# Will this change to a Trainium2 kernel pass its check?

The kernel runs 3 model parts in a row (pe, gru, lumina) on the 8 cores of one Trainium2 chip. It is written with Tile and Bass and kept as a source tree under src/, which a build step joins into one file. The check builds it, runs it in the instruction-level simulator with the race detector on, and compares the outputs with a reference. The source before the change passes.

## The change

~~~diff
--- a/src/lumina/load.py
+++ b/src/lumina/load.py
@@ -1,8 +1,9 @@
 from src.common import rope
 from src.lumina import config as c
+def cond(nc, t, ins, stream):
+    return {"cond": stream.load(nc.scalar, t["lvrow"][:, :], ins["lumina_cond"][0, :].rearrange("(c p) -> c p", p=128))}
 def modulation(nc, t, ins, stream):
-    sp = nc.sync
-    k = {"cond": stream.load(sp, t["lvrow"][:, :], ins["lumina_cond"][0, :].rearrange("(c p) -> c p", p=128))}
+    sp, k = nc.sync, {}
     k["b_mod"] = [stream.load(sp, t["bmod"][32 * n : 32 * n + 1, :], ins["lumina_b_mod"][c.W * n : c.W * n + c.W].partition_broadcast(1)) for n in range(3)]
     k["w_mod"] = [w_mod(nc, t, ins, stream, m) for m in range(2)]
     return k
--- a/src/lumina/mod.py
+++ b/src/lumina/mod.py
@@ -6,18 +6,15 @@
 ALU = mybir.AluOpType
 def turn_cond(nc, a, t, k, s, stream, tk):
     stream.need(nc.tensor, tk["cond"])
-    s.ct.up(nc.tensor.transpose(a.bank_bf(6, 12), t["lvrow"][:, :], k.ident[0:12, 0:12]))
+    s.qt.up(nc.tensor.transpose(a.bank_bf(6, 12), t["lvrow"][:, :], k.ident[0:12, 0:12]))
+def silu(nc, a, t, s):
+    s.qt.wait(nc.scalar, 1)
+    s.qs.up(nc.scalar.activation(t["condb"][:, :], a.bank_bf(6, 12), AF.Silu))
 def product(nc, a, t, s, stream, tk, chunks):
-    s.cs.wait(nc.tensor, 1)
     for ch in chunks:
         stream.need(nc.tensor, tk["w_mod"][ch // 4])
         for n in range(3):
             last = nc.tensor.matmul(a.bank(7, c.W, rows=slice(32 * n, 32 * n + 1)), lhsT=t["condb"][:, ch : ch + 1], rhs=t["w_mod"][:, ch, c.W * n : c.W * n + c.W], start=ch == 0, stop=False)
-    if ch == c.K - 1:
-        s.md.up(last)
-def silu(nc, a, t, s):
-    s.ct.wait(nc.scalar, 1)
-    s.cs.up(nc.scalar.activation(t["condb"][:, :], a.bank_bf(6, 12), AF.Silu))
 def bias(nc, a, t, s, stream, tk):
     for n in range(3):
         row = slice(32 * n, 32 * n + 1)
--- a/src/pe/attention.py
+++ b/src/pe/attention.py
@@ -1,5 +1,6 @@
 from concourse import mybir
 from src.common import attend
+from src.common.warm import warm
 from src.pe import config as c
 AF = mybir.ActivationFunctionType
 ALU = mybir.AluOpType
@@ -87,9 +88,11 @@
     v = nc.vector
     s.fm.wait(v, 5)
     s.fm.up(v.tensor_reduce(out=t["fm"][:, 5:6], in_=t["fm"][:, 0:5], axis=AX.X, op=ALU.min))
+    warm(nc, a, t, 5)
     s.fm.wait(nc.tensor, 6)
     s.ex.wait(nc.tensor, PER * len(BLOCKS))
     s.fl.up(nc.tensor.matmul(a.bank(0, 128, rows=slice(0, 1)), lhsT=t["fm"][:, 5:6], rhs=k.ident32[:, :], start=True, stop=True))
+    warm(nc, a, t, 4)
 def report(nc, a, t, s):
     v = nc.vector
     s.fl.wait(v, 1)
--- a/src/pe/back.py
+++ b/src/pe/back.py
@@ -5,41 +5,41 @@
 from src.pe import ln_m, load, proj
 def section(tc, a, t, k, ins, stream, tk):
     nc = tc.nc
-    s = Sems(tc, "pb", own="h2 mv fin", pe="vt ct md mb pj fm tr", act="vec cs", dve="pp px xa st ag fi fo hr", pool="ve rs")
+    s = Sems(tc, "pb", own="h2 mv fin", pe="vt mb pj fm tr", act="vec xc", dve="pp st ag fi fo hr", pool="ve rs")
     done = {}
     a.used.clear()
     with tc.tile_critical(name="pe_back", done=done):
-        mod.turn_cond(nc, a, t, k, s, stream, tk)
-        ln_m.vectors(nc, a, t, k, s, stream, tk)
         mod.product(nc, a, t, s, stream, tk, range(12))
         mod.bias(nc, a, t, s, stream, tk)
-        warm(nc, a, t, 8, 6)
-        proj.project(nc, a, t, s, "g")
+        ln_m.vectors(nc, a, t, k, s, stream, tk)
+        proj.seed(nc, a, t, k, s)
         proj.project(nc, a, t, s, "e")
-        warm(nc, a, t, 8, 6)
+        proj.project(nc, a, t, s, "g", 0)
         ln_m.fold_mix(nc, a, t, k, s)
+        proj.project(nc, a, t, s, "g", 1)
+        ln_m.transpose(nc, a, t, k, s, "e")
+        warm(nc, a, t, 7, 6)
         ln_m.transpose(nc, a, t, k, s, "g")
-        warm(nc, a, t, 5, 6)
-        ln_m.transpose(nc, a, t, k, s, "e")
-        mod.silu(nc, a, t, s)
+        warm(nc, a, t, 4, 6)
         ln_m.store_vectors(nc, a, t, s)
         mod.store(nc, a, t, s)
-        for own in "ge":
+        proj.keep(nc, a, t, s, "e")
+        for n in range(2):
+            proj.keep(nc, a, t, s, "g", n)
+        for own in "eg":
             ln_m.store(nc, a, t, s, nc.scalar, own)
         proj.prepare(nc, t, s, stream, tk)
-        for n in range(2):
-            proj.add(nc, a, t, s, "g", n)
-            ln_m.stats(nc, t, s, "g", n)
+        ln_m.stats(nc, a, t, s, "e")
+        ln_m.aggregate(nc, t, s, "e")
+        ln_m.stats(nc, a, t, s, "g", 0)
+        ln_m.fold_out(nc, a, t, s)
+        ln_m.normalize(nc, t, s, "e")
+        ln_m.stats(nc, a, t, s, "g", 1)
         ln_m.aggregate(nc, t, s, "g")
-        proj.add(nc, a, t, s, "e")
-        ln_m.stats(nc, t, s, "e")
-        ln_m.aggregate(nc, t, s, "e")
+        ln_m.store(nc, a, t, s, nc.vector, "e")
         ln_m.normalize(nc, t, s, "g")
-        ln_m.fold_out(nc, a, t, s)
         ln_m.store(nc, a, t, s, nc.vector, "g")
-        ln_m.normalize(nc, t, s, "e")
-        ln_m.store(nc, a, t, s, nc.vector, "e")
-        for own in "ge":
+        for own in "eg":
             ln_m.rstd(nc, t, k, s, own)
         s.pj.wait(nc.sync, 1)
         tk["w_down"] = load.down(nc, t, ins, stream, 0) + tk["w_down"]
--- a/src/pe/front.py
+++ b/src/pe/front.py
@@ -1,9 +1,10 @@
 from src.common.sems import Sems, close
 from src.common.warm import warm
 from src.lumina import load as l_load
+from src.lumina import mod
 from src.pe import attention, attention_true_max, ln_a, load, proj, qkv
 from src.pe import config as c
-PE = """H12 T0 H3 T1 H2 B K0 T2 Q0 V0 T3 V1 x0 y0 c0 c1 c2 T4 c3 c4 c5 T5 H2 K1 Q1 T6 k0 q0 T7 k1 V2 x1 T8 q1 y1 V3 T9
+PE = """H6 M H6 T0 H3 T1 H2 B K0 T2 Q0 V0 T3 V1 x0 y0 c0 c1 c2 T4 c3 c4 c5 T5 H2 K1 Q1 T6 k0 q0 T7 k1 V2 x1 T8 q1 y1 V3 T9
         h3 K2 x2 k2 H12"""
 ACT = "T0 W T1 B K0 T2 Q0 D0 V0 T3 V1 D1 c0 c1 c2 T4 y0 c3 c4 c5 T5 K1 Q1 T6 T7 V2 T8 y1 V3 T9 K2"
 DVE = """S0 G0 S1 N0 G1 A W S2 N1 G2 S3 N2 G3 S4 N3 G4 F0 x0 y0 S5 N4 G5 X0 S6 N5 G6 S7 N6 G7 S8 N7 G8 S9 N8 G9 F1 x1 y1
@@ -16,11 +17,13 @@
         yield step[0], int(step[1:] or 0)
 def section(tc, a, t, k, ins, stream):
     nc, tk = tc.nc, {}
-    s = Sems(tc, "pf", own="ws fg fin", pe="bm tr ct pj rt nr pv st2 po fl", act="be ht cd cs qb nq vv ex ln",
+    s = Sems(tc, "pf", own="ws fg fin", pe="bm tr ct pj rt nr pv st2 po fl qt", act="be ht cd cs qb nq vv ex ln qs",
              dve="fr vec st ag hr t1 qc ro sq nk kb cl fm rc nd", pool="ve rs wo")
     def pe(order):
         for op, i in steps(order):
-            if op == "T":
+            if op == "M":
+                mod.turn_cond(nc, a, t, k, s, stream, tk)
+            elif op == "T":
                 ln_a.transpose(nc, a, t, k, s, i)
             elif op == "B":
                 ln_a.biases(nc, a, t, s, stream, tk)
@@ -84,13 +87,15 @@
     a.used.clear()
     attention_true_max.expect_to_skip(tc)
     with tc.tile_critical(name="pe_front", done=done):
+        tk.update(l_load.cond(nc, t, ins, stream))
         tk.update(load.first(nc, t, ins, stream))
-        nc.scalar.preload_act_table_set("natural_log_exp_and_others")
         tk.update(load.second(nc, t, s, ins, stream, tk))
         tk.update(l_load.modulation(nc, t, ins, stream))
         for i in range(c.TILES):
             ln_a.rstd(nc, t, k, s, i)
         pe(PE)
+        mod.silu(nc, a, t, s)
+        nc.scalar.preload_act_table_set("natural_log_exp_and_others")
         act(ACT)
         dve(DVE)
         attention.programs(nc, a, t, k, s, late)
--- a/src/pe/ln_m.py
+++ b/src/pe/ln_m.py
@@ -1,10 +1,11 @@
 from concourse import mybir
 from src.common import norm
 from src.pe import config as c
-from src.pe.proj import OWN, bc
+from src.pe.proj import OWN, READY, bc, place
 AF = mybir.ActivationFunctionType
 ALU = mybir.AluOpType
 SLOT = {"g": 10, "e": 11}
+ORDER = {"e": 1, "g": 2}
 def vectors(nc, a, t, k, s, stream, tk):
     for ticket in tk["vec"]:
         stream.need(nc.tensor, ticket)
@@ -16,16 +17,16 @@
     return t["mv"][0 : OWN[own], SLOT[own], :]
 def rs(t, own):
     return t["rs"][0 : OWN[own], SLOT[own] : SLOT[own] + 1]
-def stats(nc, t, s, own, n=0):
-    s.xa.wait(nc.vector, n + 1 if own == "g" else 3)
+def stats(nc, a, t, s, own, n=0):
+    s.pj.wait(nc.vector, READY[own, n])
     raw = t["raw"][0 : OWN[own], SLOT[own] - 10, 6 * n : 6 * n + 6]
-    s.st.up(nc.vector.bn_stats(out=raw, in_=t["xb_" + own][:, 512 * n : 512 * n + 512]))
+    s.st.up(nc.vector.bn_stats(out=raw, in_=place(a, own, n)))
 def aggregate(nc, t, s, own):
     parts = 2 if own == "g" else 1
-    s.st.wait(nc.vector, 2 if own == "g" else 3)
+    s.st.wait(nc.vector, READY[own, parts - 1])
     s.ag.up(nc.vector.bn_aggr(out=mv(t, own), in_=t["raw"][0 : OWN[own], SLOT[own] - 10, 0 : 6 * parts]))
     if own == "e":
-        s.ag.wait(nc.vector, 2)
+        s.ag.wait(nc.vector, 1)
         s.fi.up(norm.fold_in(nc, mv(t, "e")))
 def fold_mix(nc, a, t, k, s):
     s.fi.wait(nc.tensor, 1)
@@ -38,24 +39,24 @@
     s.fo.up(norm.fold_out(nc, mv(t, "e")))
 def rstd(nc, t, k, s, own):
     if own == "g":
-        s.ag.wait(nc.gpsimd, 1)
+        s.ag.wait(nc.gpsimd, 2)
     else:
         s.fo.wait(nc.gpsimd, 2)
     s.rs.up(norm.rstd(nc, mv(t, own)[:, 1:2], rs(t, own), k.mhalf[0 : OWN[own], 0:1], c.EPS, s.ve, 1.0 if own == "g" else -1.0))
 def normalize(nc, t, s, own):
-    s.rs.wait(nc.vector, 1 if own == "g" else 2)
+    s.rs.wait(nc.vector, ORDER[own])
+    s.xc.wait(nc.vector, 1 if own == "e" else 3)
     s.hr.up(norm.normalize(nc, t["h2_" + own][:, :], t["xb_" + own][:, :], mv(t, own)[:, 0:1], rs(t, own)))
 def transpose(nc, a, t, k, s, own):
     h = t["h2_" + own]
+    s.hr.wait(nc.tensor, ORDER[own])
     if own == "g":
-        s.hr.wait(nc.tensor, 1)
         for ch in range(c.K):
             ps = a.bank_bf(4 + ch // 5, 96, at=128 * (ch % 5))
             last = nc.tensor.transpose(ps, h[:, 128 * ch : 128 * ch + 128], k.ident[0:96, 0:96])
             if ch in (4, 7):
                 s.tr.up(last)
     else:
-        s.hr.wait(nc.tensor, 2)
         s.fo.wait(nc.tensor, 1)
         for j in range(4):
             last = nc.tensor.transpose(a.bank_bf(3 - j // 2, 128, at=128 * (j % 2)), h[:, 128 * j : 128 * j + 128], k.ident)
@@ -70,18 +71,17 @@
 def store(nc, a, t, s, eng, own):
     on_act = eng is nc.scalar
     s.vec.wait(eng, 1)
+    s.tr.wait(eng, 2 * ORDER[own] if on_act else 2 * ORDER[own] - 1)
     if own == "g":
-        s.tr.wait(eng, 2 if on_act else 1)
         for ch in range(5, 8) if on_act else range(5):
             scale(nc, t, s, eng, ch, t["h2T"][:, ch, 0:96], a.bank_bf(4 + ch // 5, 96, at=128 * (ch % 5)))
     else:
-        s.tr.wait(eng, 4 if on_act else 3)
         for j in range(2, 4) if on_act else range(2):
             for f in range(2):
                 scale(nc, t, s, eng, 4 * f + j, t["h2T"][:, 4 * f + j, 96:160], a.bank_bf(3 - j // 2, 64, at=128 * (j % 2) + 64 * f))
 def prepare(nc, t, s):
     for own in "ge":
-        s.bb.up(nc.vector.tensor_tensor(out=t["bb_" + own][:, :], in0=bc(t, own, 2), in1=bc(t, own, 3), op=ALU.mult))
+        s.bb.up(nc.vector.tensor_tensor(out=t["bb_" + own][:, :], in0=bc(t, own, "ls_m"), in1=bc(t, own, "b_down"), op=ALU.mult))
 def residual(nc, t, s):
     s.bb.wait(nc.vector, 2)
     for own in "ge":
--- a/src/pe/load.py
+++ b/src/pe/load.py
@@ -2,7 +2,7 @@
 from src.common import rope
 from src.pe import config as c
 VECS = (("pe_g_m", 0, 8), ("pe_b_m", 8, 8), ("pe_b_up", 16, 32))
-BC = ("pe_ls_a", "pe_b_o", "pe_ls_m", "pe_b_down")
+BC = ("pe_ls_a", "pe_ls_m", "pe_b_down")
 def first(nc, t, ins, stream):
     k = {"w": [], "cs": []}
     sp, pool = nc.sync, nc.gpsimd
@@ -34,12 +34,13 @@
     k["w_o"] = [stream.load(nc.sync, t["w_o"][:, 4 * m : 4 * m + 4, :], w_o[:, 4 * m : 4 * m + 4, :]) for m in range(2)]
     for half in range(2):
         k["w_up", half] = [stream.load(nc.sync, t[f"w_up{half}"][:, 2 * m : 2 * m + 2, :], w_up[:, 2 * m : 2 * m + 2, 2048 * half : 2048 * half + 2048]) for m in range(4)]
+    k["b_o"] = stream.load(nc.sync, t["b_o"][:, :], ins["pe_b_o"][:].partition_broadcast(1))
     k["bc"] = [stream.load(nc.sync, t["bc_g"][:, j, :], ins[name][:].partition_broadcast(128)) for j, name in enumerate(BC)]
     k["bc_e"] = []
     for n in range(2):
         for ticket in k["bc"]:
             stream.need(nc.sync, ticket)
-        k["bc_e"].append(stream.load(nc.sync, t["bc_e"][64 * n : 64 * n + 64, :, :], t["bc_g"][64 * n : 64 * n + 64, :, 512 * n : 512 * n + 512]))
+        k["bc_e"].append(stream.load(nc.sync, t["bc_e"][64 * n : 64 * n + 64, :, :], t["bc_g"][64 * n : 64 * n + 64, 1:3, 512 * n : 512 * n + 512]))
     s.hr.wait(nc.sync, c.TILES)
     return k
 def down(nc, t, ins, stream, part):
--- a/src/pe/mlp.py
+++ b/src/pe/mlp.py
@@ -37,7 +37,7 @@
         s.dn.wait(nc.vector, n + 1)
         s.xm.wait(nc.vector, 2)
     tmp = t["bb_" + own][:, cols]
-    s.fy.up(nc.vector.tensor_tensor(out=tmp, in0=a.bank(2 + n if own == "g" else 6, rows=rows), in1=bc(t, own, 2)[:, cols], op=ALU.mult))
+    s.fy.up(nc.vector.tensor_tensor(out=tmp, in0=a.bank(2 + n if own == "g" else 6, rows=rows), in1=bc(t, own, "ls_m")[:, cols], op=ALU.mult))
     s.fy.wait(nc.vector, s.fy.count())
     s.y.up(nc.vector.tensor_tensor(out=t["y_" + own][:, cols], in0=t["xb_" + own][:, cols], in1=tmp, op=ALU.add))
 
--- a/src/pe/plan.py
+++ b/src/pe/plan.py
@@ -46,14 +46,16 @@
     "recv": ("D", 37376, (128, 8, 160), BF),
     "xo_g": ("D", 39936, (96, 1024), BF),
     "xo_e": ("D", 41984, (128, 512), BF),
-    "bc_g": ("D", 43008, (128, 4, 1024), BF),
-    "bc_e": ("D", 51200, (128, 4, 512), BF),
+    "bc_g": ("D", 43008, (128, 3, 1024), BF),
+    "b_o": ("D", 49152, (1, 1024), BF),
+    "bc_e": ("D", 51200, (128, 2, 512), BF),
     "xb_g": ("D", 55296, (96, 1024), F32),
     "xb_e": ("D", 59392, (128, 512), F32),
     "h2T": ("D", 61440, (128, 8, 160), BF),
     "ones": ("D", 64000, (128, 128), BF),
     "vrow": ("D", 64256, (48, 128), BF),
     "hid": ("D", 4096, (128, 32, 160), BF),
+    "lb_o": ("D", 19456, (1, 1024), BF),
     "bb_g": ("D", 19456, (96, 1024), F32),
     "bb_e": ("D", 23552, (128, 512), F32),
     "h2_g": ("D", 25600, (96, 1024), BF),
--- a/src/pe/proj.py
+++ b/src/pe/proj.py
@@ -2,8 +2,11 @@
 from src.pe import config as c
 ALU = mybir.AluOpType
 OWN = {"g": 96, "e": 128}
-def bc(t, own, j):
-    return t["bc_" + own][0 : OWN[own], j, :]
+def bc(t, own, name):
+    i = ("ls_m", "b_down").index(name)
+    return t["bc_" + own][0 : OWN[own], i + 1 if own == "g" else i, :]
+def place(a, own, n=0):
+    return a.bank(n, rows=slice(0, 96)) if own == "g" else a.bank(2)
 def fold_scale(nc, t, s, stream, tk):
     s.ro.wait(nc.gpsimd, 12)
     stream.need(nc.gpsimd, tk["bc"][0])
@@ -11,29 +14,30 @@
         stream.need(nc.gpsimd, tk["w_o"][ch // 4])
         s.wo.up(nc.gpsimd.tensor_tensor(out=t["w_o"][:, ch, :], in0=t["w_o"][:, ch, :], in1=t["bc_g"][:, 0, :], op=ALU.mult))
 def prepare(nc, t, s, stream, tk):
-    v = nc.vector
-    for ticket in tk["bc"] + tk["bc_e"]:
-        stream.need(v, ticket)
-    for i, own in enumerate("ge"):
-        tmp, xb = t["bb_" + own][:, :], t["xb_" + own][:, :]
-        s.pp.up(v.tensor_tensor(out=tmp, in0=bc(t, own, 0), in1=bc(t, own, 1), op=ALU.mult))
-        s.pp.wait(v, i + 1)
-        s.px.up(v.tensor_tensor(out=xb, in0=t["xo_" + own][:, :], in1=tmp, op=ALU.add))
-def project(nc, a, t, s, own):
-    if own == "g":
-        for n in range(2):
-            for ch in range(8):
-                last = nc.tensor.matmul(a.bank(n, rows=slice(0, 96)), lhsT=t["recv"][:, ch, 0 : c.G], rhs=t["w_o"][:, ch, 512 * n : 512 * n + 512], start=ch == 0, stop=ch == 7)
-            s.pj.up(last)
-    else:
-        for ch in range(8):
-            for n in range(2):
-                last = nc.tensor.matmul(a.bank(2, rows=slice(64 * n, 64 * n + 64)), lhsT=t["recv"][:, ch, c.G :], rhs=t["w_o"][:, ch, 512 * n : 512 * n + 512], start=ch == 0, stop=ch == 7)
-        s.pj.up(last)
-def add(nc, a, t, s, own, n=0):
-    s.pj.wait(nc.vector, n + 1 if own == "g" else 3)
-    s.px.wait(nc.vector, 1 if own == "g" else 2)
-    rows, cols = slice(0, OWN[own]), slice(512 * n, 512 * n + 512)
-    xb = t["xb_" + own][:, cols]
-    s.xa.up(nc.vector.tensor_tensor(out=xb, in0=a.bank(n if own == "g" else 2, rows=rows), in1=xb, op=ALU.add))
+    for ticket in [tk["b_o"], tk["bc"][0]]:
+        stream.need(nc.vector, ticket)
+    s.pp.up(nc.vector.tensor_tensor(out=t["lb_o"][:, :], in0=t["bc_g"][0:1, 0, :], in1=t["b_o"][:, :], op=ALU.mult))
+def seed(nc, a, t, k, s):
+    pe = nc.tensor
+    s.pp.wait(pe, 1)
+    for own, n in (("e", 0), ("g", 0), ("g", 1)):
+        m, cols = OWN[own], slice(512 * n, 512 * n + 512)
+        pe.matmul(place(a, own, n), lhsT=k.ident[0:m, 0:m], rhs=t["xo_" + own][:, cols], start=True, stop=False, skip_group_check=True)
+        if own == "g":
+            pe.matmul(place(a, own, n), lhsT=t["ones"][0:1, 0:96], rhs=t["lb_o"][:, cols], start=False, stop=False, skip_group_check=True)
+        else:
+            for f in range(2):
+                pe.matmul(a.bank(2, rows=slice(64 * f, 64 * f + 64)), lhsT=t["ones"][0:1, 0:64], rhs=t["lb_o"][:, 512 * f : 512 * f + 512], start=False, stop=False, skip_group_check=True)
+def project(nc, a, t, s, own, n=0):
+    for ch in range(8):
+        if own == "g":
+            last = nc.tensor.matmul(place(a, own, n), lhsT=t["recv"][:, ch, 0 : c.G], rhs=t["w_o"][:, ch, 512 * n : 512 * n + 512], start=False, stop=ch == 7, skip_group_check=True)
+        else:
+            for f in range(2):
+                last = nc.tensor.matmul(a.bank(2, rows=slice(64 * f, 64 * f + 64)), lhsT=t["recv"][:, ch, c.G :], rhs=t["w_o"][:, ch, 512 * f : 512 * f + 512], start=False, stop=ch == 7, skip_group_check=True)
+    s.pj.up(last)
+READY = {("e", 0): 1, ("g", 0): 2, ("g", 1): 3}
+def keep(nc, a, t, s, own, n=0):
+    s.st.wait(nc.scalar, READY[own, n])
+    s.xc.up(nc.scalar.copy(t["xb_" + own][:, 512 * n : 512 * n + 512], place(a, own, n)))
 
~~~

## Review

The diff moves the lumina conditioning transpose into the front section and adds tiles b_o and lb_o to src/pe/plan.py. This look, from that plan hunk, asks which regions and offsets the old and new tiles occupy, and which tiles share the bytes of lb_o, b_o and bc_e.

~~~text
$ cat -n src/pe/plan.py | sed -n '1,80p'
1	from src.common.arena import BF, F32, I32
2	PLAN = {
3	    "x": ("A", 0, (128, 10, 1024), BF),
4	    "hT": ("A", 20480, (128, 8, 1280), BF),
5	    "wraw": ("A", 40960, (128, 3, 8, 128), BF),
6	    "wqkv": ("A", 47104, (128, 3, 8, 128), BF),
7	    "hrow0": ("A", 53248, (128, 1024), BF),
8	    "hrow1": ("A", 55296, (128, 1024), BF),
9	    "hrow2": ("D", 30720, (128, 1024), BF),
10	    "qk0": ("A", 57344, (128, 2, 1280), BF),
11	    "csrow": ("A", 62464, (128, 2, 10, 32), BF),
12	    "w_down": ("A", 0, (128, 32, 1024), BF),
13	    "w_up0": ("B", 0, (128, 8, 2048), BF),
14	    "w_up1": ("B", 32768, (128, 8, 2048), BF),
15	    "w_o": ("C", 0, (128, 8, 1024), BF),
16	    "csdup": ("D", 19456, (128, 2, 10, 128), BF),
17	    "vec": ("D", 3136, (128, 48), F32),
18	    "gain": ("D", 3328, (128, 8), F32),
19	    "bqk": ("D", 3872, (128, 2), BF),
20	    "gb_a": ("D", 3424, (128, 2, 8), BF),
21	    "mv": ("D", 3456, (128, 16, 2), F32),
22	    "rs": ("D", 3584, (128, 16), F32),
23	    "beff": ("D", 3648, (128, 4), F32),
24	    "raw": ("D", 3680, (128, 2, 12), F32),
25	    "ksm": ("D", 3776, (128, 8), F32),
26	    "fm": ("D", 3808, (128, 8), F32),
27	    "flag": ("D", 3840, (1, 1), I32),
28	    "fmx": ("D", 2912, (128, 2, 3), F32),
29	    "cosT": ("D", 4096, (128, 1280), BF),
30	    "sinT": ("D", 6656, (128, 1280), BF),
31	    "QA": ("D", 9216, (128, 1280), BF),
32	    "QB": ("D", 11776, (128, 1280), BF),
33	    "KA": ("D", 28160, (128, 1280), BF),
34	    "KB": ("D", 61440, (128, 1280), BF),
35	    "V": ("D", 14336, (128, 10, 192), BF),
36	    "bvrow": ("D", 18176, (1, 128), BF),
37	    "bvraw": ("D", 18432, (1, 128), BF),
38	    "sq0": ("D", 25600, (128, 512), BF),
39	    "sq1": ("D", 26624, (128, 512), BF),
40	    "rope_tmp": ("D", 32768, (128, 2, 512), BF),
41	    "PT": ("D", 19456, (128, 3, 1024), BF),
42	    "nmx": ("D", 27648, (128, 10, 2), BF),
43	    "rc": ("D", 30720, (128, 2, 256), F32),
44	    "cl": ("D", 32768, (128, 2, 256), F32),
45	    "send": ("D", 34816, (128, 8, 160), BF),
46	    "recv": ("D", 37376, (128, 8, 160), BF),
47	    "xo_g": ("D", 39936, (96, 1024), BF),
48	    "xo_e": ("D", 41984, (128, 512), BF),
49	    "bc_g": ("D", 43008, (128, 4, 1024), BF),
50	    "bc_e": ("D", 51200, (128, 4, 512), BF),
51	    "xb_g": ("D", 55296, (96, 1024), F32),
52	    "xb_e": ("D", 59392, (128, 512), F32),
53	    "h2T": ("D", 61440, (128, 8, 160), BF),
54	    "ones": ("D", 64000, (128, 128), BF),
55	    "vrow": ("D", 64256, (48, 128), BF),
56	    "hid": ("D", 4096, (128, 32, 160), BF),
57	    "bb_g": ("D", 19456, (96, 1024), F32),
58	    "bb_e": ("D", 23552, (128, 512), F32),
59	    "h2_g": ("D", 25600, (96, 1024), BF),
60	    "h2_e": ("D", 27648, (128, 512), BF),
61	    "y_g": ("D", 28672, (96, 1024), BF),
62	    "y_e": ("D", 30720, (128, 512), BF),
63	}
~~~

The diff puts lb_o at D 19456, on bytes the plan gives to csdup, PT and bb_g; b_o at 49152 takes the old fourth quarter of bc_g and bc_e keeps 51200; the lumina tiles are not listed there. This look follows condb, lvrow and w_mod from the diff and asks where they are placed and used.

~~~text
$ grep -rnE 'lvrow|condb|"bmod"|"w_mod"|"D", (6[0-9]{4}|[0-9]{1,4}),|l_load|lumina_cond|turn_cond|mod\.(silu|product|bias|store)' src
src/pe/front.py:3:from src.lumina import load as l_load
src/pe/front.py:90:        tk.update(l_load.modulation(nc, t, ins, stream))
src/pe/front.py:99:        tk["w_mod"].append(l_load.w_mod(nc, t, ins, stream, 2))
src/pe/plan.py:17:    "vec": ("D", 3136, (128, 48), F32),
src/pe/plan.py:18:    "gain": ("D", 3328, (128, 8), F32),
src/pe/plan.py:19:    "bqk": ("D", 3872, (128, 2), BF),
src/pe/plan.py:20:    "gb_a": ("D", 3424, (128, 2, 8), BF),
src/pe/plan.py:21:    "mv": ("D", 3456, (128, 16, 2), F32),
src/pe/plan.py:22:    "rs": ("D", 3584, (128, 16), F32),
src/pe/plan.py:23:    "beff": ("D", 3648, (128, 4), F32),
src/pe/plan.py:24:    "raw": ("D", 3680, (128, 2, 12), F32),
src/pe/plan.py:25:    "ksm": ("D", 3776, (128, 8), F32),
src/pe/plan.py:26:    "fm": ("D", 3808, (128, 8), F32),
src/pe/plan.py:27:    "flag": ("D", 3840, (1, 1), I32),
src/pe/plan.py:28:    "fmx": ("D", 2912, (128, 2, 3), F32),
src/pe/plan.py:29:    "cosT": ("D", 4096, (128, 1280), BF),
src/pe/plan.py:30:    "sinT": ("D", 6656, (128, 1280), BF),
src/pe/plan.py:31:    "QA": ("D", 9216, (128, 1280), BF),
src/pe/plan.py:34:    "KB": ("D", 61440, (128, 1280), BF),
src/pe/plan.py:53:    "h2T": ("D", 61440, (128, 8, 160), BF),
src/pe/plan.py:54:    "ones": ("D", 64000, (128, 128), BF),
src/pe/plan.py:55:    "vrow": ("D", 64256, (48, 128), BF),
src/pe/plan.py:56:    "hid": ("D", 4096, (128, 32, 160), BF),
src/pe/mlp_section.py:5:from src.lumina import load as l_load
src/pe/mlp_section.py:23:        tk |= l_load.mlp_down(nc, t, ins, stream)
src/pe/mlp_section.py:45:        mod.store_columns(nc, a, t, s)
src/pe/back.py:3:from src.lumina import load as l_load
src/pe/back.py:12:        mod.turn_cond(nc, a, t, k, s, stream, tk)
src/pe/back.py:14:        mod.product(nc, a, t, s, stream, tk, range(12))
src/pe/back.py:15:        mod.bias(nc, a, t, s, stream, tk)
src/pe/back.py:24:        mod.silu(nc, a, t, s)
src/pe/back.py:26:        mod.store(nc, a, t, s)
src/pe/back.py:47:        tk |= l_load.projections(nc, t, ins, stream)
src/gru/section.py:6:from src.lumina import load as l_load
src/gru/section.py:46:        tk |= l_load.w_o(nc, t, ins, stream)
src/gru/section.py:48:        tk |= l_load.rows(nc, t, every, stream)
src/gru/section.py:49:        tk |= l_load.gate_up(nc, t, ins, stream)
src/gru/plan.py:24:    "gyp": ("D", 61440, (64, 768), BF),
src/gru/plan.py:25:    "gxl": ("D", 62976, (128, 384), BF),
src/common/consts.py:8:    "cst": ("D", 0, (128, 5, 128), BF),
(71 lines in all)
~~~

The forty printed lines named src/gru/plan.py and src/common/consts.py but cut off before the placement of condb, lvrow and w_mod. This look narrows to src/lumina: at which region offsets do those tiles lie, and which others share them?

~~~text
$ grep -rnE ': \("[CD]", [0-9]+|: \("[AB]", [0-9]+.*BF|lvrow|condb|bmod|bank_bf\(6|bank\(7|s\.(ct|cs|md|qt|qs)\.' src/lumina
src/lumina/plan.py:3:    "w_mod": ("A", 0, (128, 12, 1152), BF),
src/lumina/plan.py:4:    "modv": ("D", 14336, (65, 384), F32),
src/lumina/plan.py:5:    "bmod": ("D", 64512, (65, 384), BF),
src/lumina/plan.py:6:    "lvrow": ("D", 18688, (12, 128), BF),
src/lumina/plan.py:7:    "condb": ("D", 18944, (128, 12), BF),
src/lumina/plan.py:8:    "lwraw": ("C", 0, (128, 12, 576), BF),
src/lumina/plan.py:9:    "lgrow": ("C", 13824, (3, 128), BF),
src/lumina/plan.py:10:    "lcs": ("C", 14080, (128, 2, 2, 32), BF),
src/lumina/plan.py:11:    "lcsdup": ("C", 14336, (128, 2, 2, 128), BF),
src/lumina/plan.py:12:    "modrow": ("C", 15360, (72, 128), F32),
src/lumina/plan.py:13:    "cosL": ("C", 15872, (128, 256), BF),
src/lumina/plan.py:14:    "sinL": ("D", 18944, (128, 256), BF),
src/lumina/plan.py:15:    "modT": ("D", 15104, (128, 72), F32),
src/lumina/plan.py:16:    "scaleT": ("D", 15392, (128, 72), F32),
src/lumina/plan.py:17:    "modb": ("D", 15680, (128, 72), BF),
src/lumina/plan.py:18:    "lbias": ("D", 3904, (128, 16), F32),
src/lumina/plan.py:19:    "lgv": ("D", 3968, (128, 4), F32),
src/lumina/plan.py:20:    "lraw": ("D", 4000, (128, 12), F32),
src/lumina/plan.py:21:    "lmv": ("D", 4064, (128, 4), F32),
src/lumina/plan.py:22:    "lbv": ("D", 64512, (1, 192), BF),
src/lumina/plan.py:23:    "lgp": ("D", 64256, (1, 128), BF),
src/lumina/plan.py:24:    "lgs": ("D", 3008, (1, 4), BF),
src/lumina/plan.py:25:    "lsb": ("D", 2944, (128, 4), F32),
src/lumina/plan.py:26:    "lflag": ("D", 2976, (1, 1), I32),
src/lumina/plan.py:27:    "lwqkv": ("D", 31744, (128, 6, 576), BF),
src/lumina/plan.py:30:    "lw_oa": ("A", 0, (128, 8, 1536), BF),
src/lumina/plan.py:31:    "lw_ob": ("A", 24576, (128, 4, 1536), BF),
src/lumina/plan.py:32:    "lw_gate": ("A", 36864, (128, 12, 512), BF),
src/lumina/plan.py:33:    "lw_up": ("A", 49152, (128, 12, 512), BF),
src/lumina/plan.py:34:    "lw_down": ("C", 0, (128, 4, 1536), BF),
src/lumina/plan.py:35:    "mod2": ("D", 4096, (128, 384), F32),
src/lumina/plan.py:36:    "mod3": ("D", 5632, (128, 384), F32),
src/lumina/plan.py:37:    "mod4": ("D", 7168, (128, 384), F32),
src/lumina/plan.py:38:    "mod5": ("D", 8704, (128, 384), F32),
src/lumina/plan.py:39:    "lt32": ("D", 10240, (128, 384), F32),
src/lumina/plan.py:40:    "lxm": ("D", 11776, (128, 384), F32),
src/lumina/plan.py:41:    "lh1": ("D", 13312, (128, 384), BF),
src/lumina/plan.py:42:    "hn_own": ("B", 0, (128, 6, 32), BF),
src/lumina/plan.py:43:    "hn_all": ("C", 12288, (128, 8, 6, 32), BF),
src/lumina/plan.py:44:    "hn2": ("B", 3456, (128, 6, 256), BF),
(75 lines in all)
~~~

Answer: lvrow takes D 18688 to 18944 and condb starts at 18944, past bvraw (18432 plus 256 is 18688) and below csdup at 19456; w_mod lies at A 0 over x and hT, with product still in the back section. This look, from the front.py hunk, asks which step lists and handlers order the engines.

~~~text
$ cat -n src/pe/front.py | sed -n '1,80p'
1	from src.common.sems import Sems, close
2	from src.common.warm import warm
3	from src.lumina import load as l_load
4	from src.pe import attention, attention_true_max, ln_a, load, proj, qkv
5	from src.pe import config as c
6	PE = """H12 T0 H3 T1 H2 B K0 T2 Q0 V0 T3 V1 x0 y0 c0 c1 c2 T4 c3 c4 c5 T5 H2 K1 Q1 T6 k0 q0 T7 k1 V2 x1 T8 q1 y1 V3 T9
7	        h3 K2 x2 k2 H12"""
8	ACT = "T0 W T1 B K0 T2 Q0 D0 V0 T3 V1 D1 c0 c1 c2 T4 y0 c3 c4 c5 T5 K1 Q1 T6 T7 V2 T8 y1 V3 T9 K2"
9	DVE = """S0 G0 S1 N0 G1 A W S2 N1 G2 S3 N2 G3 S4 N3 G4 F0 x0 y0 S5 N4 G5 X0 S6 N5 G6 S7 N6 G7 S8 N7 G8 S9 N8 G9 F1 x1 y1
10	         k0 q0 N9 X1 k1 q1 x2 X2 Z k2"""
11	LATE = (("V4", "", ""), ("Q2", "V4", ""), ("", "Q2", "y2"), ("y2 q2", "", ""), ("", "y2", "q2"))
12	UNIT = {"K": lambda g: 2 * g, "Q": lambda g: 2 * g + 1}
13	NORM = {"x": "K", "y": "Q"}
14	def steps(order):
15	    for step in order.split():
16	        yield step[0], int(step[1:] or 0)
17	def section(tc, a, t, k, ins, stream):
18	    nc, tk = tc.nc, {}
19	    s = Sems(tc, "pf", own="ws fg fin", pe="bm tr ct pj rt nr pv st2 po fl", act="be ht cd cs qb nq vv ex ln",
20	             dve="fr vec st ag hr t1 qc ro sq nk kb cl fm rc nd", pool="ve rs wo")
21	    def pe(order):
22	        for op, i in steps(order):
23	            if op == "T":
24	                ln_a.transpose(nc, a, t, k, s, i)
25	            elif op == "B":
26	                ln_a.biases(nc, a, t, s, stream, tk)
27	            elif op in "Hh":
28	                s.vv.wait(nc.tensor, 4 if op == "h" else 0)
29	                warm(nc, a, t, i, 7)
30	            elif op in "xy":
31	                qkv.norms(nc, a, t, k, s, UNIT[NORM[op]](i))
32	            elif op == "c":
33	                qkv.table_block(nc, a, t, k, s, i)
34	            elif op == "V":
35	                qkv.values(nc, a, t, s, i)
36	            elif op in "KQ":
37	                qkv.project(nc, a, t, s, UNIT[op](i))
38	            else:
39	                qkv.rotate(nc, a, t, k, s, UNIT[op.upper()](i))
40	    def act(order):
41	        for op, i in steps(order):
42	            if op == "D":
43	                qkv.duplicate(nc, t, s, stream, tk, i)
44	            elif op == "W":
45	                ln_a.scale_weights(nc, t, s, stream, tk, nc.scalar, range(3))
46	            elif op == "T":
47	                ln_a.evacuate(nc, a, t, s, i)
48	            elif op == "B":
49	                ln_a.store_biases(nc, a, t, s, stream, tk)
50	            elif op == "c":
51	                qkv.store_block(nc, a, t, s, i)
52	            elif op == "V":
53	                qkv.store_values(nc, a, t, s, i)
54	            elif op == "y":
55	                qkv.store_norms(nc, a, t, s, 2 * i + 1)
56	            else:
57	                qkv.add_bias(nc, a, t, s, UNIT[op](i))
58	    def dve(order):
59	        for op, i in steps(order):
60	            if op == "S":
61	                ln_a.stats(nc, t, s, stream, tk, i)
62	            elif op == "G":
63	                ln_a.aggregate(nc, t, s, i)
64	            elif op == "N":
65	                ln_a.normalize(nc, t, s, i)
66	            elif op in "xy":
67	                qkv.square(nc, t, s, UNIT[NORM[op]](i))
68	            elif op == "X":
69	                qkv.store_norms(nc, a, t, s, 2 * i)
70	            elif op == "F":
71	                qkv.frame(nc, t, s, i)
72	            elif op == "Z":
73	                qkv.key_bound(nc, t, s)
74	            elif op == "A":
75	                ln_a.gain(nc, t, s, stream, tk)
76	            elif op == "W":
77	                ln_a.scale_weights(nc, t, s, stream, tk, nc.vector, range(3, 8))
78	            else:
79	                qkv.combine(nc, a, t, s, UNIT[op.upper()](i))
80	    def late(n):
~~~

Those lines showed the step lists and handlers but not the emission order of silu and preload. Open hazards: bank 6 reuse after turn_cond, ident readiness, bytes 18944 to 18968 until product, lost cs wait, renumbered pj and st counts, lb_o over PT. This look reads on in front.py: what follows, and how does the section close?

~~~text
$ cat -n src/pe/front.py | sed -n '80,125p'
80	    def late(n):
81	        for engine, order in zip((pe, act, dve), LATE[n] if n < len(LATE) else ()):
82	            engine(order)
83	    done = {}
84	    a.used.clear()
85	    attention_true_max.expect_to_skip(tc)
86	    with tc.tile_critical(name="pe_front", done=done):
87	        tk.update(load.first(nc, t, ins, stream))
88	        nc.scalar.preload_act_table_set("natural_log_exp_and_others")
89	        tk.update(load.second(nc, t, s, ins, stream, tk))
90	        tk.update(l_load.modulation(nc, t, ins, stream))
91	        for i in range(c.TILES):
92	            ln_a.rstd(nc, t, k, s, i)
93	        pe(PE)
94	        act(ACT)
95	        dve(DVE)
96	        attention.programs(nc, a, t, k, s, late)
97	        s.vv.wait(nc.sync, 5)
98	        s.ro.wait(nc.sync, 12)
99	        tk["w_mod"].append(l_load.w_mod(nc, t, ins, stream, 2))
100	        tk["w_down"] = load.down(nc, t, ins, stream, 1)
101	        proj.fold_scale(nc, t, s, stream, tk)
102	        close(nc, a, s, done, "dve act pe pool", [(s.fg, ["flag", "send"])])
103	    return tk
~~~

Answer: modulation and the preload sit before pe(PE) and act(ACT), attention programs follow, and close ends the section naming dve, act, pe and pool. This look, from the Sems, stream, a.bank and warm names in the diff, asks how common code writes banks and places tiles.

~~~text
$ grep -rnE '^ +(def|return|self|if|for|raise|assert|warm|last|nc|eng|done|sem|n |k|t |bank|while|else|q|key|tc)|^def|^class' src/common
src/common/first.py:6:def route(core):
src/common/first.py:9:    return rank, CoreAddress.from_physical(there), get_dma_mask_from_physical(logical_to_physical_core_id(core, 0), there)
src/common/first.py:10:def to_first(tc, sends, wholes, stream):
src/common/first.py:13:        for arm in tc.SwitchCoreId([mybir.EngineType.Pool], n=NODE):
src/common/first.py:15:            for place, source in sends:
src/common/first.py:17:            if rank == 0:
src/common/norm.py:3:def fold_in(nc, mv):
src/common/norm.py:4:    return nc.vector.scalar_tensor_tensor(mv[:, 1:2], mv[:, 0:1], mv[:, 0:1], mv[:, 1:2], ALU.mult, ALU.add)
src/common/norm.py:5:def fold_mix(nc, ps, mix, mv):
src/common/norm.py:6:    return nc.tensor.matmul(ps, lhsT=mix, rhs=mv, start=True, stop=True)
src/common/norm.py:7:def fold_out(nc, mv):
src/common/norm.py:8:    return nc.vector.scalar_tensor_tensor(mv[:, 1:2], mv[:, 0:1], mv[:, 0:1], mv[:, 1:2], ALU.mult, ALU.subtract)
src/common/norm.py:9:def rstd(nc, var, out, mhalf, eps, sem, sign=1.0):
src/common/norm.py:10:    if sign == 1.0:
src/common/norm.py:12:    else:
src/common/norm.py:14:    sem.wait(nc.gpsimd, sem.up(first))
src/common/norm.py:15:    return nc.gpsimd.tensor_tensor(out=out, in0=out, in1=mhalf, op=ALU.pow)
src/common/norm.py:16:def normalize(nc, out, x, mean, r):
src/common/norm.py:17:    return nc.vector.tensor_scalar(out, x, mean, r, ALU.subtract, ALU.mult)
src/common/warm.py:1:def warm(nc, a, t, n, bank=7, times=4):
src/common/warm.py:3:    for _ in range(n):
src/common/warm.py:4:        nc.tensor.matmul(a.bank(bank, 128 * times).rearrange("p (n c) -> p n c", n=times), lhsT=t["ones"][:, :], rhs=ones, start=True, stop=True)
src/common/arena.py:9:class Tensors(dict):
src/common/arena.py:10:    def __init__(self, used):
src/common/arena.py:12:        self.used = used
src/common/arena.py:13:    def __getitem__(self, name):
src/common/arena.py:14:        self.used.add(name)
src/common/arena.py:15:        return super().__getitem__(name)
src/common/arena.py:16:class Arena:
src/common/arena.py:17:    def __init__(self, nc):
src/common/arena.py:18:        self.nc = nc
src/common/arena.py:20:        self.slab = nc.alloc_sbuf_tensor("arena_slab", [128, TOTAL], mybir.dt.uint8)
src/common/arena.py:21:        self.base = base
src/common/arena.py:22:        self.pairs = [nc.alloc_psum_tensor(f"banks{2 * i}{2 * i + 1}", [128, 2 * BANK], F32) for i in range(4)]
src/common/arena.py:23:        self.used = set()
src/common/arena.py:24:        self.t = Tensors(self.used)
src/common/arena.py:25:    def place(self, plan):
src/common/arena.py:26:        for name, (region, offset, shape, dtype) in plan.items():
src/common/arena.py:29:            for n in shape[1:]:
src/common/arena.py:31:            assert offset % 32 == 0 and offset + size <= room, (name, offset, size, room)
(168 lines in all)
~~~

Answer in part: src/common/warm.py lines 1 to 4 show warm writing bank 7 by default with start=True from ones; src/common/arena.py line 31 asserts offsets divisible by 32; Sems and stream were cut off. This look, from the attention.py hunk, asks whether bank 7 holds live attention data where the two warm runs now write.

~~~text
$ cat -n src/pe/attention.py | sed -n '36,112p'
36	            last = nc.tensor.matmul(a.bank(pair + h, Q, at=Q * kt), lhsT=t["K" + x][:, 128 * j : 128 * j + 128], rhs=t["Q" + x][:, q], start=True, stop=True)
37	    s.st2.up(last)
38	def exponentials(nc, a, t, s, n):
39	    s.kb.wait(nc.scalar, 5)
40	    s.st2.wait(nc.scalar, n + 1)
41	    s.po.wait(nc.scalar, n - 2)
42	    s.ex.up(nc.scalar.activation(t["PT"][:, n % 3, :], a.bank(pair_of(n)[0], 1024), AF.Exp, bias=t["ksm"][:, 7:8], scale=c.SCALE))
43	def weigh(nc, a, t, s, n):
44	    b = n // PER
45	    s.ex.wait(nc.tensor, n + 1)
46	    if n % PER == 0:
47	        s.nd.wait(nc.tensor, 2 * b - 2)
48	        s.nk.wait(nc.tensor, 3)
49	        s.nq.wait(nc.tensor, 3 if b else 0)
50	    s.vv.wait(nc.tensor, 5 if n == PER - 1 else 4)
51	    for kt in range(2):
52	        j = 2 * (n % PER) + kt
53	        for h in range(2):
54	            last = nc.tensor.matmul(a.bank(2 + b % 2, Q, at=Q * h), lhsT=t["V"][:, j, 64 * h : 64 * h + 128], rhs=t["PT"][:, n % 3, 512 * h + Q * kt : 512 * h + Q * kt + Q],
55	                                    start=j == 0 and h == 0, stop=j == c.TILES - 1, skip_group_check=True)
56	    s.po.up(last)
57	def slots(t, b, h):
58	    at = BLOCKS[b]
59	    if at < c.FIRST:
60	        return t["send"][head(h), at // 64 : at // 64 + 4, c.G :], lambda x: x.rearrange("p (r i) -> p r i", r=4)
61	    step = (at - c.FIRST) // 128
62	    out = t["send"][head(h), :, 0 : c.G].rearrange("p r (t i) -> p t r i", t=6)[:, step : step + 2, :, :]
63	    return out, lambda x: x.rearrange("p (t r i) -> p t r i", t=2, r=8)
64	def divide(nc, a, t, k, s, b):
65	    v, bank, last = nc.vector, 2 + b % 2, b + 1 == len(BLOCKS)
66	    s.po.wait(v, PER * b + PER)
67	    cl, rc = t["cl"][:, b % 2, :], t["rc"][:, b % 2, :]
68	    for h in range(2):
69	        s.cl.up(v.tensor_scalar(cl[head(h)], a.bank(bank, Q, rows=head(1 - h), at=Q * h), FLOOR, None, ALU.max))
70	    s.cl.wait(v, 2 * b + 2)
71	    s.fm.up(v.tensor_reduce(out=t["fm"][:, b : b + 1], in_=cl, axis=AX.X, op=ALU.min))
72	    if last:
73	        s.cl.wait(nc.scalar, 2 * b + 2)
74	        s.rc.wait(nc.scalar, b - 1)
75	        s.nd.wait(nc.scalar, 2 * b - 2)
76	        s.ln.wait(nc.scalar, s.ln.up(attend.log_sums(nc, cl, rc)))
77	        s.ln.up(attend.inverse(nc, rc))
78	        cross_minimum(nc, a, t, k, s)
79	        s.ln.wait(v, 2)
80	    else:
81	        s.rc.up(v.reciprocal(rc, cl))
82	        s.rc.wait(v, b + 1)
83	    for h in range(2):
84	        out, cut = slots(t, b, h)
85	        s.nd.up(attend.weigh(nc, out, cut(a.bank(bank, Q, rows=head(h), at=Q * h)), cut(rc[head(h)])))
86	def cross_minimum(nc, a, t, k, s):
87	    v = nc.vector
88	    s.fm.wait(v, 5)
89	    s.fm.up(v.tensor_reduce(out=t["fm"][:, 5:6], in_=t["fm"][:, 0:5], axis=AX.X, op=ALU.min))
90	    s.fm.wait(nc.tensor, 6)
91	    s.ex.wait(nc.tensor, PER * len(BLOCKS))
92	    s.fl.up(nc.tensor.matmul(a.bank(0, 128, rows=slice(0, 1)), lhsT=t["fm"][:, 5:6], rhs=k.ident32[:, :], start=True, stop=True))
93	def report(nc, a, t, s):
94	    v = nc.vector
95	    s.fl.wait(v, 1)
96	    s.fm.up(v.tensor_reduce(out=t["fm"][0:1, 6:7], in_=a.bank(0, 128, rows=slice(0, 1)), axis=AX.X, op=ALU.min))
97	    s.fm.wait(v, 7)
98	    s.fg.up(v.tensor_scalar(t["flag"][:, :], t["fm"][0:1, 6:7], UNSAFE, None, ALU.is_le))
99	def programs(nc, a, t, k, s, late):
100	    steps = PER * len(BLOCKS)
101	    for n in range(2):
102	        scores(nc, a, t, s, n)
103	    for n in range(steps):
104	        if n + 2 < steps:
105	            scores(nc, a, t, s, n + 2)
106	        exponentials(nc, a, t, s, n)
107	        weigh(nc, a, t, s, n)
108	        late(n)
109	        if n % PER == PER - 1:
110	            divide(nc, a, t, k, s, n // PER)
111	    report(nc, a, t, s)
~~~

Answer: weigh at line 45 waits for each exponential, so after the last weigh they precede the warm calls; the numbers in pair_of stayed unread. A new hazard is that ls_m moves down in bc_g (47104 to 45056) and bc_e (53248 to 51200). From the printed src/gru/plan.py name, what does GRU place there?

~~~text
$ cat -n src/gru/plan.py | sed -n '1,40p'
1	from src.common.arena import BF, F32
2	PLAN = {
3	    "w_in": ("B", 0, (128, 6, 2304), BF),
4	    "w_back": ("B", 27648, (128, 6, 2304), BF),
5	    "gw_o": ("B", 55296, (128, 6, 768), BF),
6	    "gtr": ("D", 27136, (128, 6, 64), BF),
7	    "gb_ol": ("D", 27904, (128, 384), BF),
8	    "gxT": ("D", 38656, (128, 6, 96), BF),
9	    "gsel": ("D", 39808, (97, 6, 32), BF),
10	    "gdrz": ("D", 55296, (97, 1536), BF),
11	    "gdn": ("D", 19456, (97, 768), BF),
12	    "gh": ("D", 40960, (128, 192), F32),
13	    "gh0": ("D", 41728, (128, 192), BF),
14	    "gzh": ("D", 42112, (128, 192), BF),
15	    "gon": ("D", 42496, (128, 192), BF),
16	    "ghT": ("D", 43008, (128, 6, 6, 32), BF),
17	    "gr": ("D", 45312, (128, 192), F32),
18	    "gz": ("D", 46080, (128, 192), F32),
19	    "gt": ("D", 49152, (128, 192), F32),
20	    "gn": ("D", 49920, (128, 192), F32),
21	    "glast": ("D", 50688, (128, 6, 32), BF),
22	    "gb_o": ("D", 51200, (64, 768), BF),
23	    "gom": ("D", 54272, (128, 192), F32),
24	    "gyp": ("D", 61440, (64, 768), BF),
25	    "gxl": ("D", 62976, (128, 384), BF),
26	    "gyl": ("D", 14336, (128, 384), BF),
27	}
~~~

Answer: gb_o occupies D 51200 to 52736 on partitions 0 to 63, which covers those partitions of the new bc_e ls_m quarter (51200 to 52224) and part of b_down; the old ls_m lay at 53248, outside gb_o. gt, gn and glast lie from 49152 over b_o. This look asks who loads gb_o, and what fires that load before or after the last bc reads.

~~~text
$ grep -rnE '"gb_o"|"gt"|"ghT"|bc_e|bc\(t|from src\.gru|g_load|gru_load|s\.(y|fy|bb|xm)\.|ln_m\.(prepare|residual)|mlp\.(finish|output|add|store|last)' src
src/pe/proj.py:5:def bc(t, own, j):
src/pe/proj.py:15:    for ticket in tk["bc"] + tk["bc_e"]:
src/pe/proj.py:19:        s.pp.up(v.tensor_tensor(out=tmp, in0=bc(t, own, 0), in1=bc(t, own, 1), op=ALU.mult))
src/pe/mlp.py:38:        s.xm.wait(nc.vector, 2)
src/pe/mlp.py:40:    s.fy.up(nc.vector.tensor_tensor(out=tmp, in0=a.bank(2 + n if own == "g" else 6, rows=rows), in1=bc(t, own, 2)[:, cols], op=ALU.mult))
src/pe/mlp.py:41:    s.fy.wait(nc.vector, s.fy.count())
src/pe/mlp.py:42:    s.y.up(nc.vector.tensor_tensor(out=t["y_" + own][:, cols], in0=t["xb_" + own][:, cols], in1=tmp, op=ALU.add))
src/pe/plan.py:50:    "bc_e": ("D", 51200, (128, 4, 512), BF),
src/pe/ln_m.py:84:        s.bb.up(nc.vector.tensor_tensor(out=t["bb_" + own][:, :], in0=bc(t, own, 2), in1=bc(t, own, 3), op=ALU.mult))
src/pe/ln_m.py:86:    s.bb.wait(nc.vector, 2)
src/pe/ln_m.py:88:        s.xm.up(nc.vector.tensor_tensor(out=t["xb_" + own][:, :], in0=t["xb_" + own][:, :], in1=t["bb_" + own][:, :], op=ALU.add))
src/pe/mlp_section.py:2:from src.gru import drive
src/pe/mlp_section.py:3:from src.gru import load as gru_load
src/pe/mlp_section.py:14:        s.bb.wait(nc.sync, 2)
src/pe/mlp_section.py:15:        tk |= gru_load.small(nc, t, ins, stream)
src/pe/mlp_section.py:18:        tk |= gru_load.w_in(nc, t, ins, stream)
src/pe/mlp_section.py:20:        tk |= gru_load.weights(nc, t, ins, stream)
src/pe/mlp_section.py:41:        ln_m.prepare(nc, t, s)
src/pe/mlp_section.py:42:        ln_m.residual(nc, t, s)
src/pe/mlp_section.py:48:        mlp.finish(nc, a, t, s, "g", 0)
src/pe/mlp_section.py:51:        mlp.finish(nc, a, t, s, "g", 1)
src/pe/load.py:38:    k["bc_e"] = []
src/pe/load.py:42:        k["bc_e"].append(stream.load(nc.sync, t["bc_e"][64 * n : 64 * n + 64, :, :], t["bc_g"][64 * n : 64 * n + 64, :, 512 * n : 512 * n + 512]))
src/gru/drive.py:1:from src.gru import config as c
src/gru/recur.py:2:from src.gru import config as c
src/gru/recur.py:3:from src.gru.drive import N, R, Z, rows, turn
src/gru/recur.py:18:            last = pe.matmul(out, lhsT=t["ghT"][:, step, q, :], rhs=t["w_back"][:, q, at + c.W * g : at + c.W * g + c.W],
src/gru/recur.py:30:    s.n.up(nc.scalar.activation(t["gn"][:, :], t["gt"][:, :], AF.Tanh))
src/gru/recur.py:36:    s.t1.up(v.tensor_tensor(out=t["gt"][:, :], in0=a.bank(N, c.W, at=c.W), in1=t["gr"][:, :], op=ALU.mult))
src/gru/recur.py:38:    s.t2.up(v.tensor_tensor(out=t["gt"][:, :], in0=a.bank(N, c.W), in1=t["gt"][:, :], op=ALU.add))
src/gru/recur.py:59:        s.hm.up(nc.vector.tensor_copy(t["ghT"][:, n, 0:4, :], cut(a.bank(3, 128))))
src/gru/recur.py:71:            s.hl.up(nc.scalar.copy(t["ghT"][p, n, 4:6, :], src))
src/gru/recur.py:77:    src = t["ghT"][:, n, :, 0:16]
src/gru/section.py:3:from src.gru import config as c
src/gru/section.py:4:from src.gru import drive, load, out, recur
src/gru/section.py:68:                mlp.finish(nc, a, t, s, "e")
src/gru/plan.py:16:    "ghT": ("D", 43008, (128, 6, 6, 32), BF),
src/gru/plan.py:19:    "gt": ("D", 49152, (128, 192), F32),
src/gru/plan.py:22:    "gb_o": ("D", 51200, (64, 768), BF),
src/gru/load.py:1:from src.gru import config as c
(52 lines in all)
~~~

Answer: src/pe/mlp_section.py waits bb 2 on sync at line 14 and calls gru_load.small at line 15, while src/gru/section.py line 68 runs mlp.finish for e, which reads bc_e through mlp.py line 40. This look asks, in src/gru/load.py, whether small loads gb_o, on which queue, and with what ticket.

~~~text
$ cat -n src/gru/load.py | sed -n '1,50p'
1	from src.gru import config as c
2	def chunked(src, dst, stream, queue):
3	    rows = src.rearrange("(g r) n -> r g n", r=c.W)
4	    k = [stream.load(queue, dst[:, 0:4, :], rows[0:128])]
5	    for odd in range(2):
6	        k.append(stream.load(queue, dst[64 * odd : 64 * odd + 64, 4:6, :], rows[128:192, odd::2, :]))
7	    return k
8	def w_in(nc, t, ins, stream):
9	    w = ins["gru_w_in"].rearrange("(c p) n -> p c n", p=128)
10	    return {"w_in": [stream.load(nc.sync, t["w_in"][:, 3 * m : 3 * m + 3, :], w[:, 3 * m : 3 * m + 3, :]) for m in range(2)]}
11	def weights(nc, t, ins, stream):
12	    sp, k = nc.sync, {}
13	    k["w_back"] = chunked(ins["gru_w_back"], t["w_back"], stream, sp)
14	    k["gw_o"] = chunked(ins["gru_w_o"], t["gw_o"], stream, sp)
15	    return k
16	def small(nc, t, ins, stream):
17	    sp = nc.sync
18	    k = {"gh0": [stream.load(sp, t["gh0"][32 * g : 32 * g + 16, :], ins["gru_h0"][:, c.W * g : c.W * g + c.W]) for g in range(c.FOLD)]}
19	    k["gb_o"] = [stream.load(sp, t["gb_o"][:, :], ins["gru_b_o"][:].partition_broadcast(64))]
20	    k["gb_ol"] = []
21	    for g in range(4):
22	        at = c.OUT_W * (g % 2)
23	        k["gb_ol"].append(stream.load(sp, t["gb_ol"][32 * g : 32 * g + 32, :], ins["gru_b_o"][at : at + c.OUT_W].partition_broadcast(32)))
24	    return k
25	def last_rows(nc, t, stream):
26	    return [stream.load(nc.sync, t["gxl"][32 * g : 32 * g + 32, :], t["y_g"][64:96, c.OUT_W * (g % 2) : c.OUT_W * (g % 2) + c.OUT_W]) for g in range(4)]
27	def bias(nc, t, ins, stream):
28	    return {"gb": [stream.load(nc.sync, t["gdrz"][96:97, :], ins["gru_b_in"][0:1536].partition_broadcast(1)),
29	                   stream.load(nc.sync, t["gdn"][96:97, :], ins["gru_b_in"][1536:2304].partition_broadcast(1))]}
~~~

Answer: line 19 loads gb_o, partitions 0 to 63, on nc.sync inside small, so bytes 51200 to 52736 are rewritten after bb 2. This look, from line 68 of src/gru/section.py, asks where mlp.finish for e stands on the vector engine and whether any wait on gb_o comes before it.

~~~text
$ cat -n src/gru/section.py | sed -n '22,90p'
22	        down_e(nc, a, t, s, e, 4)
23	        for b in range(6):
24	            drive.all_rows(nc, a, t, s, stream, tk, b)
25	        down_e(nc, a, t, s, e, 6)
26	        for gate in (0, 2, 1):
27	            drive.share(nc, a, t, s, stream, tk, 0, gate)
28	        for step in range(c.STEPS):
29	            for gate in (0, 2, 1):
30	                recur.state_share(nc, a, t, s, stream, tk, step, gate)
31	            if step + 1 < c.STEPS:
32	                drive.share(nc, a, t, s, stream, tk, step + 1, 0)
33	                warm(nc, a, t, 1)
34	                drive.share(nc, a, t, s, stream, tk, step + 1, 2)
35	            else:
36	                out.early(nc, a, t, s, stream, tk)
37	            recur.turn_state(nc, a, t, k, s, step, "zh")
38	            if step + 1 < c.STEPS:
39	                drive.share(nc, a, t, s, stream, tk, step + 1, 1)
40	                down_e(nc, a, t, s, e, 7)
41	                warm(nc, a, t, 1 if step > 1 else 0)
42	            recur.turn_state(nc, a, t, k, s, step, "on")
43	            warm(nc, a, t, 2 if step < 4 else 0)
44	        out.last(nc, a, t, s)
45	        s.dn.wait(nc.sync, 1)
46	        tk |= l_load.w_o(nc, t, ins, stream)
47	        s.dn.wait(nc.sync, 2)
48	        tk |= l_load.rows(nc, t, every, stream)
49	        tk |= l_load.gate_up(nc, t, ins, stream)
50	        recur.store_rest(nc, a, t, s, 0)
51	        for b in (1, 3, 5):
52	            drive.store_all(nc, a, t, s, b)
53	        for step in range(c.STEPS):
54	            recur.gates(nc, a, t, s, step)
55	            recur.store_rest(nc, a, t, s, step + 1)
56	        for ticket in tk["gh0"]:
57	            stream.need(nc.vector, ticket)
58	        s.h.up(nc.vector.tensor_copy(t["gh"][:, :], t["gh0"][:, :]))
59	        recur.store_main(nc, a, t, s, 0)
60	        drive.store_rows(nc, a, t, s)
61	        for b in (0, 2, 4):
62	            drive.store_all(nc, a, t, s, b)
63	        for step in range(c.STEPS):
64	            recur.products(nc, a, t, s, step)
65	            recur.store_main(nc, a, t, s, step + 1)
66	            if step == 2:
67	                s.dn.wait(nc.vector, 2)
68	                mlp.finish(nc, a, t, s, "e")
69	                s.ye.up(nc.vector.drain(fusable=True))
70	        out.add_last(nc, a, t, s)
71	        s.yl.wait(nc.vector, 1)
72	        ln.stats(nc, t, s, t["gyl"][:, :])
73	        out.add_early(nc, a, t, s)
74	        ln.mix(nc, a, t, k, s, 2)
75	        ln.unmix(nc, a, t, s, 2)
76	        for n in range(1, 6):
77	            recur.keep(nc, t, s, n)
78	        out.residuals(nc, t, s, stream, tk)
79	        ln.rstd(nc, t, k, s)
80	        ln.normalize_first(nc, t, s)
81	        ln.transpose(nc, a, t, k, s, t["lh1"], 2, 3)
82	        ln.store(nc, a, t, s, t["hn_own"][:, :, :], 2, 3)
83	        warm(nc, a, t, 18)
84	        close(nc, a, s, done, "dve act pe pool", [(s.ho, ["hn_own"])], [every])
85	def down_e(nc, a, t, s, steps, n):
86	    for _, i in zip(range(n), steps):
87	        last = mlp.down_e(nc, a, t, i)
88	        if i in (17, mlp.M - 1):
89	            s.dn.up(last)
~~~

Answer: lines 66 to 69 run mlp.finish e after step 2; above it lines 56 and 57 need gh0, and no printed line before it needs gb_o on the vector engine. This look, from the stream tickets, asks whether a later sync ticket also implies gb_o is complete, and how arena tiles share the slab.

~~~text
$ grep -rnE 'ticket|dma_start|then_inc|wait_ge|sem_ge|alloc_sem|alloc_sbuf|at_address|self\.t\[|self\.slab|def (load|need|place|close)|class (S|A)|self\.(sem|sems|count|counts|lanes|queue|seen|n)\b' src/common
src/common/arena.py:16:class Arena:
src/common/arena.py:20:        self.slab = nc.alloc_sbuf_tensor("arena_slab", [128, TOTAL], mybir.dt.uint8)
src/common/arena.py:25:    def place(self, plan):
src/common/arena.py:33:            self.t[name] = self.nc.alloc_sbuf_tensor_at(name, list(shape), dtype, offset=self.base + start + offset)
src/common/stream.py:2:class Stream:
src/common/stream.py:6:        self.seen = {}
src/common/stream.py:7:    def load(self, queue, out, in_):
src/common/stream.py:10:            self.rings[key] = [0, [self.tc.alloc_semaphore(f"load_{key.split('.')[-1]}_{i}") for i in range(DEPTH)]]
src/common/stream.py:14:            queue.wait_ge(sem, 16 * turn)
src/common/stream.py:15:        queue.dma_start(out=out, in_=in_).then_inc(sem, 16)
src/common/stream.py:18:    def need(self, engine, ticket):
src/common/stream.py:19:        sem, value = ticket
src/common/stream.py:21:        if value > self.seen.get(key, 0):
src/common/stream.py:22:            engine.wait_ge(sem, value)
src/common/stream.py:23:            self.seen[key] = value
src/common/consts.py:27:            return self.t["cst"][:, MATS.index(name), :]
src/common/consts.py:29:            return self.t["gmix"][:, FOLDS.index(name), :]
src/common/consts.py:30:        return self.t[{"eps6": "eps"}.get(name, name)]
src/common/rope.py:3:def load(stream, queue, source, csrow, j, blocks):
src/common/rope.py:4:    tickets, tile = [], 0
src/common/rope.py:7:        tickets.append(stream.load(queue, csrow[:, j, tile : tile + w, :], src))
src/common/rope.py:9:    return tickets
src/common/sems.py:2:class Sem:
src/common/sems.py:4:        self.sem = tc.alloc_semaphore(name)
src/common/sems.py:5:        self.n = self.base = 0
src/common/sems.py:6:        self.seen = {}
src/common/sems.py:8:        self.base = self.n
src/common/sems.py:11:        return self.n - self.base
src/common/sems.py:13:        inst.then_inc(self.sem, by)
src/common/sems.py:14:        self.n += by
src/common/sems.py:15:        return self.count()
src/common/sems.py:19:        if value > self.base and value > self.seen.get(key, 0):
src/common/sems.py:20:            engine.wait_ge(self.sem, value)
src/common/sems.py:21:            self.seen[key] = value
src/common/sems.py:22:class Sems:
src/common/sems.py:37:def close(nc, a, s, done, engines, early=(), dram=(), most=None, late=()):
~~~

Answer: stream.py lines 10 to 15 give each queue a ring of semaphores, and a reused slot waits for its earlier load, so a later sync load that reuses gb_o's slot likely implies gb_o is complete; arena.py line 33 makes each tile a separate tensor at an address. The question for the check is whether finish e reads bytes now belonging to gb_o.

## Verdict

1. The change drops pe_b_o from BC and copies only rows 1 and 2 of bc_g, without ls_a, to bc_e, so bc_e shrinks to two quarters and its ls_m moves from D 53248 to 51200.
2. src/gru/plan.py line 22 puts gb_o at 51200, 64 partitions of 1536 bytes. Before, those bytes held ls_a and b_o, dead by then, and ls_m lay beyond them.
3. src/pe/mlp_section.py lines 14 and 15 release gru_load.small after bb 2; src/gru/load.py line 19 loads gb_o. bb 2 covers b_down, but mlp.py line 40 still reads ls_m of e, and src/gru/section.py lines 66 to 68 run that on the vector engine after step 2. Nothing guards it: this likely fires. The ring in stream.py likely orders gb_o before that read, so a bad read outweighs a data race.
4. Back counts: the diff numbers pj, st and xc in the order e, g0, g1, and hr and tr in the order e, g, and normalize waits for keep; no cycle appears in those hunks.
5. condb at 18944 lies below csdup at 19456 and beyond bvraw; in the lumina plan sinL starts at the same byte, and when it is written was not read. attention.py line 45 puts the warm writes after every exponential.
6. Open: the first writer of bank 6 after turn_cond, the fold_mix bank, ident readiness, the section closing that replaces the cs wait, and lb_o over PT. They weigh less than step 3.

Forecast: bad read.

## The check

~~~text
tile_stack_pe_gru_lumina.py: 49 modules, 2193 lines
E   concourse.bass_interp.WorkerFailure: Worker process crashed during simulation: 1 (exit code 1), 2 (exit code 1), 3 (exit code 1), 4 (exit code 1), 5 (exit code 1), 6 (exit code 1), 7 (exit code 1), 8 (exit code 1)
E   Worker 1 raised RuntimeError: Attempt to read data for sbuf tensor timed_kernel/bc_e_154 (id: 60) accessed memory that's potentially conflicting with
E     - timed_kernel/gb_o_212 (debug: Some(OpDebugInfo(OpDebugInfoData { op_name: None, tensorizer_id: None, filename: Some("tile_stack_pe_gru_lumina.py"), lineno: Some(36), bass_funcname: Some("common_arena__Arena.place"), kernel_name: Some("test_tile_stack_pe_gru_lumina:timed_kernel"), 
E    [len(self.mem_ids) = 164]
E   caused by RuntimeError: in instruction I-3881: OpDebugInfo(OpDebugInfoData { op_name: None, tensorizer_id: None, filename: Some("tile_stack_pe_gru_lumina.py"), lineno: Some(841), bass_funcname: Some("pe_mlp__finish"), kernel_name: Some("test_tile_stack_pe_gru_lumina:timed_kernel"), 
E   (The other workers' errors are in this exception's `raised`, and on stderr.)
1 failed
~~~

## Finding the cause

Answer: the check confirms that finish reads bc_e bytes that conflict with gb_o, as forecast. The bytes 53248 to 55296 that held ls_m and b_down of e before are candidates again. This look asks, in src/pe/mlp_section.py, which loads and vector steps lie between prepare and the GRU section, and where finish for g reads.

~~~text
$ cat -n src/pe/mlp_section.py | sed -n '1,60p'
1	from src.common.sems import Sems, close
2	from src.gru import drive
3	from src.gru import load as gru_load
4	from src.lumina import bound, fold, mod, tables
5	from src.lumina import load as l_load
6	from src.pe import ln_m, mlp
7	def section(tc, a, t, k, ins, stream, tk, every):
8	    nc = tc.nc
9	    s = Sems(tc, "pm", own="ge y fin", pe="mt gt bt lt lp up dn", act="ld", dve="mc bs lf lw lc fy se gm bb xm lq ls lb lf2")
10	    done = {}
11	    a.used.clear()
12	    with tc.tile_critical(name="pe_mlp", done=done):
13	        s.gm.wait(nc.sync, 1)
14	        s.bb.wait(nc.sync, 2)
15	        tk |= gru_load.small(nc, t, ins, stream)
16	        row = stream.load(nc.sync, t["modrow"][:, :], every.rearrange("r o (c p) -> (r o c) p", p=128))
17	        s.up.wait(nc.sync, mlp.M // 2)
18	        tk |= gru_load.w_in(nc, t, ins, stream)
19	        s.up.wait(nc.sync, mlp.M)
20	        tk |= gru_load.weights(nc, t, ins, stream)
21	        s.lw.wait(nc.sync, 1)
22	        s.bt.wait(nc.sync, 1)
23	        tk |= l_load.mlp_down(nc, t, ins, stream)
24	        for m in range(mlp.M):
25	            mlp.up(nc, a, t, s, stream, tk, m)
26	            if m == 24:
27	                tables.transpose(nc, a, t, k, s)
28	        s.ge.wait(nc.tensor, mlp.M - 3)
29	        fold.head_vectors(nc, a, t, k, s, stream, tk)
30	        bound.spread(nc, a, t, s)
31	        mod.columns(nc, a, t, k, s, stream, row)
32	        s.lc.wait(nc.tensor, 1)
33	        mlp.down_g(nc, a, t, s, stream, tk, 0)
34	        fold.biases(nc, a, t, s, stream, tk)
35	        mlp.down_g(nc, a, t, s, stream, tk, 1)
36	        for m in range(mlp.M):
37	            mlp.gelu(nc, a, t, s, m)
38	            if m == 14:
39	                tables.duplicate(nc, t, s, stream, tk)
40	        s.gm.up(nc.vector.memset(t["gh0"][:, :], 0.0))
41	        ln_m.prepare(nc, t, s)
42	        ln_m.residual(nc, t, s)
43	        bound.squares(nc, t, s, stream, tk)
44	        tables.store(nc, a, t, s)
45	        mod.store_columns(nc, a, t, s)
46	        fold.projections(nc, t, s, stream, tk)
47	        drive.selectors(nc, t, k, s)
48	        mlp.finish(nc, a, t, s, "g", 0)
49	        fold.store(nc, a, t, s)
50	        bound.store(nc, a, t, s)
51	        mlp.finish(nc, a, t, s, "g", 1)
52	        close(nc, a, s, done, "dve act pe", [(s.ge, ["hid", 2]), (s.y, ["y_g"])], [every])
~~~

This look asks which tiles of all plans in src/ are placed in region D from offset 43000 to 56000, and which lines use gom, so that the bytes 53248 to 55296 can be judged for bc_e against every live neighbour.

~~~text
$ grep -rnE '\("D", (4[3-9][0-9]{3}|5[0-5][0-9]{3}),|"gom"' src
src/pe/plan.py:49:    "bc_g": ("D", 43008, (128, 3, 1024), BF),
src/pe/plan.py:50:    "b_o": ("D", 49152, (1, 1024), BF),
src/pe/plan.py:51:    "bc_e": ("D", 51200, (128, 2, 512), BF),
src/pe/plan.py:52:    "xb_g": ("D", 55296, (96, 1024), F32),
src/gru/recur.py:43:    s.om.up(v.tensor_scalar(t["gom"][:, :], t["gz"][:, :], -1.0, 1.0, ALU.mult, ALU.add))
src/gru/recur.py:46:    s.on.up(v.tensor_tensor(out=t["gon"][:, :], in0=t["gom"][:, :], in1=t["gn"][:, :], op=ALU.mult))
src/gru/plan.py:10:    "gdrz": ("D", 55296, (97, 1536), BF),
src/gru/plan.py:16:    "ghT": ("D", 43008, (128, 6, 6, 32), BF),
src/gru/plan.py:17:    "gr": ("D", 45312, (128, 192), F32),
src/gru/plan.py:18:    "gz": ("D", 46080, (128, 192), F32),
src/gru/plan.py:19:    "gt": ("D", 49152, (128, 192), F32),
src/gru/plan.py:20:    "gn": ("D", 49920, (128, 192), F32),
src/gru/plan.py:21:    "glast": ("D", 50688, (128, 6, 32), BF),
src/gru/plan.py:22:    "gb_o": ("D", 51200, (64, 768), BF),
src/gru/plan.py:23:    "gom": ("D", 54272, (128, 192), F32),
~~~

Answer: finish for g stays inside mlp_section.py lines 48 and 51, and the grep shows gom at 54272 as the tile of the printed list that starts between 53248 and 55296. The question for this run is whether bc_e placed at 53248 keeps ls_m of e intact until finish reads it in the GRU section.

The message names a read of bc_e in pe_mlp finish that meets bytes of gb_o. The change cuts bc_e in src/pe/plan.py to two quarters at D 51200, so ls_m of e takes 51200 to 52224, where the old layout kept dead rows; ls_m lay at 53248 before. src/gru/plan.py line 22 places gb_o at 51200 with 1536 bytes per partition. src/pe/mlp_section.py lines 14 and 15 start gru_load.small after bb 2, and src/gru/load.py line 19 writes gb_o. Then src/gru/section.py line 68 runs mlp.finish for e, whose line 40 of src/pe/mlp.py reads ls_m, now overwritten. At 53248, ls_m ends at 54272, where gom begins; gom overlaps part of b_down, last read before bb 2.

~~~diff
--- a/src/pe/plan.py
+++ b/src/pe/plan.py
@@ -48,7 +48,7 @@
     "xo_e": ("D", 41984, (128, 512), BF),
     "bc_g": ("D", 43008, (128, 3, 1024), BF),
     "b_o": ("D", 49152, (1, 1024), BF),
-    "bc_e": ("D", 51200, (128, 2, 512), BF),
+    "bc_e": ("D", 53248, (128, 2, 512), BF),
     "xb_g": ("D", 55296, (96, 1024), F32),
     "xb_e": ("D", 59392, (128, 512), F32),
     "h2T": ("D", 61440, (128, 8, 160), BF),
~~~

The conflict between bc_e and gb_o should disappear, because ls_m and b_down of e lie at 53248 to 55296 again, beyond gb_o. The check likely passes; the hazards left open in the front and back sections could still show a different failure.

~~~text
tile_stack_pe_gru_lumina.py: 49 modules, 2193 lines
Relative error of output 0 in the simulator: 3.139e-03
Relative error of output 1 in the simulator: 4.559e-03
Relative error of output 2 in the simulator: 5.003e-03
1 passed
~~~

## Why

The change cut bc_e in src/pe/plan.py from four rows to two but left it at D 51200, so ls_m of e moved from 53248 to 51200, where gb_o of src/gru/plan.py also starts. In src/pe/mlp_section.py the sync queue waits for bb 2, which covers the b_down product but not the later read of ls_m in finish, and then loads gb_o. src/gru/section.py line 68 calls mlp.finish for e, which reads ls_m; the check reported that read of bc_e as potentially conflicting with gb_o. Moving only bc_e to 53248 made the check pass; the runs do not isolate whether a wait orders the gb_o load before that read. Here gb_o over ls_m of e failed, while the layouts that passed kept ls_m of e at 53248, beyond gb_o's end at 52736.

Read before the verdict: src/pe/plan.py:1-80, src/pe/front.py:1-80, src/pe/front.py:80-125, src/pe/attention.py:36-112, src/gru/plan.py:1-40, src/gru/load.py:1-50, src/gru/section.py:22-90.
